# Will this change to a Trainium2 kernel pass its check?

The kernel runs 3 model parts in a row (falcon3, mt5d, qwen306) on the 8 cores of one Trainium2 chip. It is written with Tile and Bass and kept as a source tree under src/, which a build step joins into one file. The check builds it, runs it in the instruction-level simulator with the race detector on, and compares the outputs with a reference. The source before the change passes.

## The change

~~~diff
--- a/src/common/arena.py
+++ b/src/common/arena.py
@@ -15,7 +15,8 @@
     placed = []
     def apart(a, b):
         first, then = (a, b) if a.last < b.first else (b, a)
-        return first.last < then.first and (not slack or first.until + slack * first.margin <= then.since)
+        margin = first.margin if first.margin > 5 else first.margin * slack
+        return first.last < then.first and first.until + margin <= then.since
     for b in sorted(bufs, key=lambda b: (-b.bytes, b.first)):
         at = 0
         for o in sorted((o for o in placed if not apart(o, b)), key=lambda o: o.offset):
@@ -30,10 +31,10 @@
     for b in used:
         b.first, b.last = spans[b.name]
         b.since, b.until = clock[b.first], clock[b.last]
-        b.margin = 15.0 if b.name in lent else 3.0
+        b.margin = 12.0 if b.name in lent else 3.0
         if b.name in loaded:
             b.margin = 0.0
-    for slack in (1.0, 0.8, 0.6, 0.4, 0.2, 0.0):
+    for slack in (1.5, 1.0, 0.6, 0.3, 0.0):
         if solve(used, slack) <= SBUF_BYTES:
             return {b.name: b for b in used}
     raise AssertionError(f"SBUF plan needs {solve(used)} of {SBUF_BYTES} bytes")
--- a/src/falcon3/attention.py
+++ b/src/falcon3/attention.py
@@ -22,6 +22,6 @@
         mm_group(nc, mix[:, e, :], [(v[:, k, e, :], sb[f"f_pt{h}"][:, k, :]) for k in range(h + 1)])
     nc.scalar.copy(sb[f"f_mix{h}"][:], mix[:].rearrange("p e t -> p (e t)"))
     exchange.gather(env, f"mix{h}", sb[f"f_mix{h}"][:])
-    env.weaver.signal(f"mix{h}", 5.0)
+    env.weaver.signal(f"mix{h}", 5.5)
     yield 0.4, 0
 
--- a/src/falcon3/config.py
+++ b/src/falcon3/config.py
@@ -9,8 +9,7 @@
 FIRST = 16
 SEND = (2 * H + H + 2 * FIRST, 2 * H + H)
 class Block:
-    def __init__(self, name, t0, n, banks):
-        self.name, self.t0, self.n, self.banks = name, t0, n, banks
-        self.half, self.at = t0 // H, t0 % H
-BLOCKS = (Block("a", 0, 128, (3, 4)), Block("b", 128, 64, (0, 1)), Block("c", 192, 64, (0, 1)))
+    def __init__(self, name, half, banks):
+        self.name, self.half, self.banks, self.t0, self.n = name, half, banks, half * H, H
+BLOCKS = (Block("a", 0, (3, 4)), Block("b", 1, (0, 1)))
 
--- a/src/falcon3/ffn.py
+++ b/src/falcon3/ffn.py
@@ -20,7 +20,7 @@
         yield 0, 0.4
 def hidden(env, b, i, grain):
     nc, sb = env.nc, env.sb
-    x = sb[f"f_h{b.half}"][:, :, b.at : b.at + b.n]
+    x = sb[f"f_h{b.half}"]
     ps = env.ps.tile([128, 4, b.n], F32, b.banks[i % 2], "gu")
     for j in range(4):
         w, m = ("f_wg", "f_wu")[j // 2] + str(i // 2), (2 * i + j % 2) % 4
@@ -45,9 +45,8 @@
             (nc.vector.tensor_copy if i % 2 else nc.scalar.copy)(y[:, 4 * i : 4 * i + 4, :], ps[:])
         yield cost(c.HT, b.n), 0
 def block(env, b, grain=16, after_tiles=None, after_hidden=None):
-    if b.at == 0:
-        yield f"x1{b.half}"
-        yield from normed(env, b.half)
+    yield f"x1{b.half}"
+    yield from normed(env, b.half)
     for i in range(c.HT // 2):
         yield f"loaded:f_wu{i // 2}1"
         if i >= 2:
--- a/src/falcon3/output.py
+++ b/src/falcon3/output.py
@@ -10,7 +10,7 @@
     exchange.open(env, f"y0g_{b.name}", f"f_y0all_{b.name}")
     own = sb[f"f_y0_{b.name}"]
     y = sum8(env, sb[f"f_yall_{b.name}"], 128, 2 * b.n, 2, "y0")
-    x1 = sb[f"f_res{b.half}"][:, :, b.at : b.at + b.n]
+    x1 = sb[f"f_res{b.half}"][:]
     nc.vector.tensor_tensor(own[:].rearrange("p (m t) -> p m t", m=2), y[:].rearrange("p (m t) -> p m t", m=2), x1, ALU.add)
     exchange.gather(env, f"y0g_{b.name}", own[:])
     env.weaver.signal(f"y0g_{b.name}", 5.5)
--- a/src/falcon3/tasks.py
+++ b/src/falcon3/tasks.py
@@ -44,7 +44,9 @@
     qkv.rope(env, acc, 1)
     yield 0, 2.0
     yield from attention.attend(env, 1)
+    env.weaver.signal("attended")
 def project(env, h):
+    yield "attended"
     yield f"mix{h}"
     yield from oproj.project(env, h)
     if h == 0:
--- a/src/mt5d/attention.py
+++ b/src/mt5d/attention.py
@@ -106,7 +106,7 @@
     sb, s_ = env.sb, b.name
     exchange.open(env, f"m0_{s_}", f"m_mixall0_{s_}")
     if b.split:
-        x0 = sb[b.x0][:, 0:3, :].rearrange("p r (m t) -> p (r m) t", m=2)
+        x0 = sb[b.x0][:, 0:3, :].rearrange("p r (m t) -> p (r m) t", m=2)[:, :, 0 : b.n]
     else:
         x0 = sb[b.x0][:]
     yield from normed(env, b, x0, "mt5d_g_a", bank)
--- a/src/qwen306/cache.py
+++ b/src/qwen306/cache.py
@@ -24,7 +24,6 @@
 def keys(env, bank):
     nc, sb = env.nc, env.sb
     for half in range(2):
-        env.stream.open(f"keys{half}")
         yield f"loaded:q_kn{half}"
         for b in range(0, 8, 2):
             ps = env.ps.tile([128, 2, c.ST, 128], BF16, bank, "kT")
--- a/src/qwen306/plan.py
+++ b/src/qwen306/plan.py
@@ -48,7 +48,7 @@
 def loads(env):
     add, ins = env.stream.add, env.ins
     for b in range(2):
-        add(f"q_kn{b}", cache(ins["qwen306_k_past"])[:, b * 8 : b * 8 + 8], f"keys{b}")
+        add(f"q_kn{b}", cache(ins["qwen306_k_past"])[:, b * 8 : b * 8 + 8], "keys")
     for buf, name in (("q_wq", "w_q"), ("q_wk", "w_k"), ("q_wv", "w_v")):
         add(buf, tiles(ins, name), "qwen")
     for b in range(2):
--- a/src/schedule.py
+++ b/src/schedule.py
@@ -19,20 +19,19 @@
     cache.prepare(env)
 def gate_qwen(env):
     env.stream.open("qwen")
-def ffns(env):
-    yield from ffn.block(env, f.BLOCKS[1], grain=8)
-    yield from ffn.block(env, f.BLOCKS[2], grain=8, after_hidden=gate_qwen)
 def first_block(env):
     exchange.open(env, "s0", "m_firstall")
-    yield from ffn.block(env, f.BLOCKS[0], after_tiles=m_tasks.send_first)
-def outputs(env, b):
-    yield from output.reduce(env, b)
-    yield from output.store(env, b)
+    yield from ffn.block(env, f.BLOCKS[0], after_tiles=m_tasks.send_first, after_hidden=gate_keys)
+def gate_keys(env):
+    env.stream.open("keys")
+def keys(env):
+    cache.rope_matrix(env)
+    yield from cache.keys(env, 2)
 def play(env):
     f_plan.loads(env)
     m_plan.loads(env)
     q_plan.loads(env)
-    a, b, c = f.BLOCKS
+    a, b = f.BLOCKS
     env.weaver.run([
         ("front", f_tasks.front(env, early)),
         ("project0", f_tasks.project(env, 0)),
@@ -41,18 +40,15 @@
         ("short", m_tasks.short(env, 6)),
         ("qwen306", q_tasks.chain(env, 6)),
         ("memory", memory.task(env, 2)),
-        ("ffns", ffns(env)),
-        ("keys", q_keys(env)),
-        ("y0_a", outputs(env, a)),
-        ("y0_b", outputs(env, b)),
+        ("reduce_a", output.reduce(env, a)),
+        ("reduce_b", output.reduce(env, b)),
+        ("ffn_b", ffn.block(env, b, grain=8, after_hidden=gate_qwen)),
+        ("keys", keys(env)),
         ("block_a", m_tasks.block(env, m.BLOCKS["a"], 3)),
         ("block_b", m_tasks.block(env, m.BLOCKS["b"], 3)),
-        ("y0_c", outputs(env, c)),
+        ("store_a", output.store(env, a)),
+        ("store_b", output.store(env, b)),
     ])
-def q_keys(env):
-    yield "loaded:m_wd"
-    cache.rope_matrix(env)
-    yield from cache.keys(env, 2)
 def run(tc, ins, outs):
     with tc.manual_schedule():
         environment.perform(tc, ins, outs, all_bufs(), DECLARED, play)
~~~

## Review

The diff rewrites the placement rule in src/common/arena.py and merges falcon3 blocks b and c, so tiles may share bytes under new margins. Does the rule with slack 0.0 still keep two tiles apart by task order or by modelled time alone?

~~~text
$ cat -n src/common/arena.py | sed -n '1,60p'
1	from concourse import mybir
2	SBUF_BYTES = 207 * 1024
3	BANK = 2048
4	F32, BF16 = mybir.dt.float32, mybir.dt.bfloat16
5	WIDTH = {F32: 4, BF16: 2}
6	class Buf:
7	    def __init__(self, name, shape, dtype):
8	        self.name, self.shape, self.dtype = name, list(shape), dtype
9	        size = WIDTH[dtype]
10	        for n in shape[1:]:
11	            size *= n
12	        self.bytes = -(-size // 32) * 32
13	        self.offset = self.first = self.last = self.since = self.until = self.margin = None
14	def solve(bufs, slack=0.0):
15	    placed = []
16	    def apart(a, b):
17	        first, then = (a, b) if a.last < b.first else (b, a)
18	        return first.last < then.first and (not slack or first.until + slack * first.margin <= then.since)
19	    for b in sorted(bufs, key=lambda b: (-b.bytes, b.first)):
20	        at = 0
21	        for o in sorted((o for o in placed if not apart(o, b)), key=lambda o: o.offset):
22	            if at + b.bytes <= o.offset:
23	                break
24	            at = max(at, o.offset + o.bytes)
25	        b.offset = at
26	        placed.append(b)
27	    return max(b.offset + b.bytes for b in placed)
28	def place(bufs, spans, clock, lent, loaded):
29	    used = [b for b in bufs if b.name in spans]
30	    for b in used:
31	        b.first, b.last = spans[b.name]
32	        b.since, b.until = clock[b.first], clock[b.last]
33	        b.margin = 15.0 if b.name in lent else 3.0
34	        if b.name in loaded:
35	            b.margin = 0.0
36	    for slack in (1.0, 0.8, 0.6, 0.4, 0.2, 0.0):
37	        if solve(used, slack) <= SBUF_BYTES:
38	            return {b.name: b for b in used}
39	    raise AssertionError(f"SBUF plan needs {solve(used)} of {SBUF_BYTES} bytes")
40	class Arena:
41	    def __init__(self, pool, plan):
42	        self.pool, self.plan, self.tiles = pool, plan, {}
43	    def __getitem__(self, name):
44	        if name not in self.tiles:
45	            b = self.plan[name]
46	            self.tiles[name] = self.pool.tile(b.shape, b.dtype, name=name, offset=b.offset)
47	        return self.tiles[name]
48	class Banks:
49	    def __init__(self, pool):
50	        self.pool, self.count = pool, 0
51	    def tile(self, shape, dtype, bank, name="ps"):
52	        self.count += 1
53	        return self.pool.tile(list(shape), dtype, name=f"{name}_{self.count}", offset=bank * BANK)
~~~

arena.py lines 16 to 18 keep tiles apart by task-step order plus a time margin, and the margin for lent tiles now survives slack 0.0; lines 36 to 39 raise on overflow. In the diff src/schedule.py calls env.weaver.run, and src/falcon3/tasks.py calls env.weaver.signal. How does the weaver, whose module is likely src/common/weave.py, choose steps, treat awaited signals and detect a stall?

~~~text
$ cat -n src/common/weave.py | sed -n '1,70p'
1	class Weaver:
2	    def __init__(self, env):
3	        self.env, self.now, self.step, self.events, self.log, self.taken = env, 0.0, 0, {}, [], set()
4	    def signal(self, name, delay=0.0):
5	        assert name not in self.events, name
6	        self.events[name] = None
7	        self._raised.append((name, delay))
8	    def unlock(self, name):
9	        self.taken.remove(name)
10	    def spawn(self, generator):
11	        self._spawned.append(generator)
12	    def ready_at(self, task):
13	        at = task["at"]
14	        if task["need"] is not None and task["need"].startswith("lock:"):
15	            at = float("inf") if task["need"][5:] in self.taken else at
16	        elif task["need"] is not None:
17	            when = self.events.get(task["need"])
18	            at = float("inf") if when is None else max(at, when)
19	        return at
20	    def run(self, tasks):
21	        live = [dict(name=name, gen=gen, at=0.0, need=None) for name, gen in tasks]
22	        while live:
23	            ready = [t for t in live if self.ready_at(t) <= self.now]
24	            if not ready:
25	                at = min(self.ready_at(t) for t in live)
26	                assert at < float("inf"), f"tasks wait for ever: {[(t['name'], t['need']) for t in live]}"
27	                self.now = at
28	                continue
29	            task = ready[0]
30	            if task["need"] is not None and task["need"].startswith("lock:"):
31	                self.taken.add(task["need"][5:])
32	            task["need"], self._raised, self._spawned = None, [], []
33	            self.step += 1
34	            self.env.begin(self.step)
35	            begun = self.now
36	            said = next(task["gen"], None)
37	            done = said is None
38	            said = said or (0.0, 0.0)
39	            if isinstance(said, str):
40	                task["need"] = said
41	            else:
42	                self.now += said[0]
43	                task["at"] = self.now + said[1]
44	            place = next((i for i, t in enumerate(live) if t is task), 0)
45	            for generator in self._spawned:
46	                live.insert(place, dict(name=task["name"] + "+", gen=generator, at=self.now, need=None))
47	            for name, delay in self._raised:
48	                self.events[name] = self.now + delay
49	            if done:
50	                live.remove(task)
51	            self.log.append((round(begun, 2), task["name"], said))
52	        return self.now
~~~

weave.py lines 23 to 29 run the first ready task in list order, and lines 25 to 26 assert when all tasks wait on unraised names; semaphores are not in these lines. src/falcon3/tasks.py now raises "attended" and makes project wait on it. What does the front wait for before that signal?

~~~text
$ cat -n src/falcon3/tasks.py | sed -n '1,70p'
1	from src.common import consts, exchange, gains
2	from src.falcon3 import attention, oproj, plan, prep, qkv
3	def front(env, extra):
4	    nc = env.nc
5	    env.stream.open("x")
6	    plan.load_small(env)
7	    nc.scalar.preload_act_table_set("natural_log_exp_and_others")
8	    consts.build(env)
9	    env.ranks()
10	    plan.load_own(env)
11	    gains.load(env)
12	    consts.causal(nc, env.sb["f_mask"][:], 128)
13	    extra(env)
14	    nc.vector.tensor_copy(env.sb["f_ga32"][:], env.sb["f_ga"][:])
15	    acc = qkv.accumulators(env)
16	    prep.transposed(env, 0)
17	    prep.transposed(env, 1)
18	    prep.squares(env, 0)
19	    prep.squares(env, 1)
20	    qkv.project(env, acc, 0)
21	    prep.transposed(env, 2)
22	    qkv.project(env, acc, 1)
23	    prep.transposed(env, 3)
24	    prep.squares(env, 2)
25	    prep.squares(env, 3)
26	    prep.stats(env)
27	    qkv.project(env, acc, 2)
28	    prep.tables(env)
29	    qkv.project(env, acc, 3)
30	    for h in range(2):
31	        exchange.open(env, f"mix{h}", f"f_mixall{h}")
32	        exchange.open(env, f"x1{h}", f"f_xall{h}")
33	    yield 14.0, 0
34	    qkv.rope(env, acc, 0)
35	    qkv.values(env, acc, 0)
36	    yield 2.2, 0
37	    at = attention.attend(env, 0)
38	    yield next(at)
39	    env.rank_pe()
40	    qkv.values(env, acc, 1)
41	    prep.own(env)
42	    gains.build(env, 7)
43	    yield from at
44	    qkv.rope(env, acc, 1)
45	    yield 0, 2.0
46	    yield from attention.attend(env, 1)
47	def project(env, h):
48	    yield f"mix{h}"
49	    yield from oproj.project(env, h)
50	    if h == 0:
51	        env.stream.wait_for("f_xall0")
52	        env.stream.open("ffn")
53	        env.stream.open("mt5d")
~~~

In tasks.py lines 33 to 46 the front waits on no name of its own before "attended", barring waits inside attend, which these lines do not show; line 51 makes the stream wait for f_xall0. The diff replaces groups keys0 and keys1 by "keys". Where are stream groups opened, added and waited for, and which modules hold lent, loaded, gains and rope_matrix?

~~~text
$ grep -rnE 'stream\.|class Stream|lent|loaded|gains\.|rope_matrix|BLOCKS|DECLARED|"attended"|wait_for' src
src/schedule.py:13:DECLARED = ("f_mixall0", "f_mixall1", "f_xall0", "f_xall1")
src/schedule.py:15:    return consts.bufs() + gains.bufs() + f_plan.bufs() + m_plan.bufs() + q_plan.bufs()
src/schedule.py:17:    for b in m.BLOCKS.values():
src/schedule.py:21:    env.stream.open("qwen")
src/schedule.py:23:    yield from ffn.block(env, f.BLOCKS[1], grain=8)
src/schedule.py:24:    yield from ffn.block(env, f.BLOCKS[2], grain=8, after_hidden=gate_qwen)
src/schedule.py:27:    yield from ffn.block(env, f.BLOCKS[0], after_tiles=m_tasks.send_first)
src/schedule.py:35:    a, b, c = f.BLOCKS
src/schedule.py:48:        ("block_a", m_tasks.block(env, m.BLOCKS["a"], 3)),
src/schedule.py:49:        ("block_b", m_tasks.block(env, m.BLOCKS["b"], 3)),
src/schedule.py:53:    yield "loaded:m_wd"
src/schedule.py:54:    cache.rope_matrix(env)
src/schedule.py:58:        environment.perform(tc, ins, outs, all_bufs(), DECLARED, play)
src/qwen306/plan.py:49:    add, ins = env.stream.add, env.ins
src/qwen306/attention.py:12:    yield from norm(env, env.sb["q_h"][:], x, gains.of(env, gain), c.K, c.B, c.D, tmp, bank)
src/qwen306/attention.py:15:    yield "loaded:q_wv"
src/qwen306/attention.py:28:        nc.vector.scalar_tensor_tensor(sb["q_qk"][:, cols], ps[:, cols], gains.of(env, name), r[:, cols], ALU.mult, ALU.mult)
src/qwen306/attention.py:51:    yield "loaded:q_v1"
src/qwen306/cache.py:19:def rope_matrix(env):
src/qwen306/cache.py:21:    cos, sin = gains.of(env, "qwen306_cos"), gains.of(env, "qwen306_sin")
src/qwen306/cache.py:27:        env.stream.open(f"keys{half}")
src/qwen306/cache.py:28:        yield f"loaded:q_kn{half}"
src/qwen306/blocks.py:26:    yield "loaded:q_wu"
src/qwen306/blocks.py:33:    yield "loaded:q_wd"
src/qwen306/tasks.py:22:    yield "loaded:q_wo"
src/common/arena.py:28:def place(bufs, spans, clock, lent, loaded):
src/common/arena.py:33:        b.margin = 15.0 if b.name in lent else 3.0
src/common/arena.py:34:        if b.name in loaded:
src/common/stream.py:4:class Stream:
src/common/stream.py:6:        self.env, self.waiting, self.count, self.free_at, self.loaded = env, [], 0, 0.0, set()
src/common/stream.py:15:    def wait_for(self, name):
src/common/stream.py:20:        self.loaded.add(name)
src/common/stream.py:27:        env.weaver.events[f"loaded:{name}"] = self.free_at + LATENCY
src/common/rehearsal.py:33:        self.step, self.spans, self.lent, self.loaded = 0, {}, set(), set()
src/common/env.py:16:            self.sb.lent.add(src.buffer)
src/common/env.py:35:    plan = place(bufs, recorder.spans, clock, recorder.lent, env.stream.loaded)
src/mt5d/config.py:21:BLOCKS = {
src/mt5d/plan.py:19:    for b in c.BLOCKS.values():
src/mt5d/plan.py:50:    add, ins = env.stream.add, env.ins
src/mt5d/memory.py:6:    yield "loaded:m_mem"
(63 lines in all)
~~~

The grep shows src/qwen306/cache.py line 21 reading gains.of inside rope_matrix, and src/schedule.py line 53 waiting for loaded:m_wd, which the diff removes. rope_matrix therefore runs at the first turn of keys. weave.py line 29 gives that turn once earlier tasks are unready. What does rope_matrix read and write?

~~~text
$ cat -n src/qwen306/cache.py | sed -n '1,60p'
1	from concourse import mybir
2	from src.common import consts, gains
3	from src.common.arena import BF16
4	from src.common.pe import transpose
5	from src.qwen306 import config as c
6	ALU = mybir.AluOpType
7	def prepare(env):
8	    nc, sb = env.nc, env.sb
9	    rot = sb["q_rot"][:]
10	    consts.diagonal(nc, rot, 128, -1.0, ahead=-64)
11	    nc.gpsimd.affine_select(out=rot, in_=rot, pattern=[[-1, 128]], compare_op=ALU.not_equal, fill=1.0, base=64, channel_multiplier=1)
12	    nc.gpsimd.memset(sb["q_maskT"][:], 0.0)
13	    nc.gpsimd.affine_select(
14	        out=sb["q_maskT"][:], in_=sb["q_maskT"][:], pattern=[[-4, 4], [-1, 16], [0, 2]],
15	        compare_op=ALU.is_equal, fill=consts.OFF, base=0, channel_multiplier=1,
16	    )
17	    nc.gpsimd.memset(sb["q_qb"][:], 0.0)
18	    nc.gpsimd.memset(sb["q_qf"][:], 0.0)
19	def rope_matrix(env):
20	    nc, sb = env.nc, env.sb
21	    cos, sin = gains.of(env, "qwen306_cos"), gains.of(env, "qwen306_sin")
22	    nc.vector.tensor_scalar(sb["q_rot"][:], sb["q_rot"][:], sin, None, ALU.mult)
23	    nc.vector.scalar_tensor_tensor(sb["q_rope"][:], sb["ident32"][:], cos, sb["q_rot"][:], ALU.mult, ALU.add)
24	def keys(env, bank):
25	    nc, sb = env.nc, env.sb
26	    for half in range(2):
27	        env.stream.open(f"keys{half}")
28	        yield f"loaded:q_kn{half}"
29	        for b in range(0, 8, 2):
30	            ps = env.ps.tile([128, 2, c.ST, 128], BF16, bank, "kT")
31	            for i in range(2):
32	                for s in range(c.ST):
33	                    transpose(env, ps[:, i, s, :], sb[f"q_kn{half}"][:, b + i, s, :])
34	            for i, copy in enumerate((nc.vector.tensor_copy, nc.scalar.copy)):
35	                copy(sb[f"q_kT{half}"][:, b + i, :], ps[:, i].rearrange("p s e -> p (s e)"))
36	            yield 8 * 0.06, 0.9
37	    env.weaver.signal("keys")
~~~

tasks.py line 42 calls gains.build in the front, after the first yield of attend(env, 0) on line 38, and line 11 calls gains.load. What tile does gains.of return, which instruction writes it, and in which of load and build?

~~~text
$ cat -n src/common/gains.py | sed -n '1,60p'
1	from src.common.arena import BF16, F32, Buf
2	from src.common.pe import transpose
3	ROWS = (
4	    ("falcon3_g_m", 2), ("mt5d_g_a", 6), ("mt5d_g_c", 6), ("mt5d_g_m", 6),
5	    ("qwen306_g_a", 8), ("qwen306_g_m", 8), ("qwen306_g_qn", 1), ("qwen306_g_kn", 1),
6	    ("qwen306_cos", 1), ("qwen306_sin", 1),
7	)
8	TOTAL = sum(n for _, n in ROWS)
9	def bufs():
10	    return [Buf("gain_rows", [TOTAL, 128], BF16), Buf("gains", [128, TOTAL], F32)]
11	def load(env):
12	    at = 0
13	    for name, n in ROWS:
14	        if name in ("qwen306_cos", "qwen306_sin"):
15	            for half in (slice(0, 64), slice(64, 128)):
16	                env.nc.sync.dma_start(out=env.sb["gain_rows"][at : at + 1, half], in_=env.ins[name][:, :])
17	        else:
18	            env.nc.sync.dma_start(out=env.sb["gain_rows"][at : at + n, :], in_=env.ins[name].rearrange("(k p) -> k p", p=128))
19	        at += n
20	def build(env, bank):
21	    ps = env.ps.tile([128, TOTAL], BF16, bank, "gains")
22	    transpose(env, ps[:], env.sb["gain_rows"][:], rows=TOTAL)
23	    env.nc.vector.tensor_copy(env.sb["gains"][:], ps[:])
24	def of(env, name):
25	    at = 0
26	    for other, n in ROWS:
27	        if other == name:
28	            return env.sb["gains"][:, at : at + n]
29	        at += n
30	    raise KeyError(name)
~~~

weave.py lines 40 to 43 let a task give way on a name or on a pause given as second number, and tasks.py line 38 passes on the first yield of attend(env, 0). Does that first yield carry a pause or a name, so that keys may run before tasks.py line 42?

~~~text
$ cat -n src/falcon3/attention.py | sed -n '1,30p'
1	from src.common import exchange
2	from src.common.arena import BF16, F32
3	from src.common.pe import mm_group, transpose
4	from src.common.softmax import softmax
5	def attend(env, h):
6	    nc, sb = env.nc, env.sb
7	    rows, keys = slice(h * 128, (h + 1) * 128), (h + 1) * 128
8	    s = env.ps.tile([128, keys], F32, 4 + h, "s")
9	    for e in range(2):
10	        nc.tensor.matmul(s[:], lhsT=sb["f_qk"][:, e, 0, rows], rhs=sb["f_qk"][:, e, 1, 0:keys], start=e == 0, stop=False)
11	    nc.tensor.matmul(s[:, rows], lhsT=sb["ident"][:], rhs=sb["f_mask"][:], start=False, stop=True)
12	    yield 0.5, 0.2
13	    yield from softmax(env, sb[f"f_p{h}"][:], s[:], sb["f_stat"][:, 4 + 4 * h : 7 + 4 * h], keys)
14	    pt = env.ps.tile([128, h + 1, 128], BF16, 6, "pt")
15	    for k in range(h + 1):
16	        transpose(env, pt[:, k, :], sb[f"f_p{h}"][:, k * 128 : (k + 1) * 128])
17	    nc.vector.tensor_copy(sb[f"f_pt{h}"][:], pt[:])
18	    yield 0.2, 0.5
19	    mix = env.ps.tile([128, 2, 128], F32, 7, "mix")
20	    v = sb["f_v"][:].rearrange("p k (q e) -> p k e q", e=2)
21	    for e in range(2):
22	        mm_group(nc, mix[:, e, :], [(v[:, k, e, :], sb[f"f_pt{h}"][:, k, :]) for k in range(h + 1)])
23	    nc.scalar.copy(sb[f"f_mix{h}"][:], mix[:].rearrange("p e t -> p (e t)"))
24	    exchange.gather(env, f"mix{h}", sb[f"f_mix{h}"][:])
25	    env.weaver.signal(f"mix{h}", 5.0)
26	    yield 0.4, 0
~~~

attention.py line 12 answers it: attend gives way with 0.5 and a pause of 0.2, so the front stops before gains.build (tasks.py line 42), while rope_matrix (cache.py lines 21 to 23) reads gains written at gains.py line 23. Open hazards: this early read, arena overlap, the keys gate, the attended cycle. Does the task chain, ahead of keys, spend time first?

~~~text
$ cat -n src/qwen306/tasks.py | sed -n '1,50p'
1	from concourse import mybir
2	from src.common import exchange
3	from src.common.exchange import sum8
4	from src.qwen306 import attention, blocks
5	from src.qwen306 import config as c
6	ALU = mybir.AluOpType
7	def take(env, bank):
8	    nc, sb = env.nc, env.sb
9	    total = sum8(env, sb["m_yall_s"], 128, 96, bank, "y1")[:].rearrange("p (k t) -> p k t", k=6)
10	    nc.vector.tensor_copy(sb["q_x"][:, 0:6, :], total)
11	    nc.scalar.copy(sb["q_x"][:, 6:8, :], total[:, 0:2, :])
12	    yield 0.5, 0.3
13	def chain(env, bank):
14	    yield "m2_s"
15	    yield from take(env, bank)
16	    exchange.open(env, "q0", "q_recv0")
17	    yield from attention.normed(env, env.sb["q_x"][:], "qwen306_g_a", bank)
18	    yield from attention.project(env, bank)
19	    yield "keys"
20	    yield from attention.attend(env, bank)
21	    exchange.open(env, "q1", "q_recv1")
22	    yield "loaded:q_wo"
23	    yield from blocks.shared_sum(env, 0, env.sb["q_x1"][:], env.sb["q_wo"], env.sb["q_mix"], c.G, env.sb["q_x"][:], bank)
24	    yield from blocks.ffn(env, bank)
25	    yield from blocks.output(env, bank)
~~~

The hunk of src/schedule.py lists short, from m_tasks, ahead of keys, and weave.py line 29 picks the first ready task. If short spent 0.2 or more on its first turn, the front would be ready again and build gains before keys. What does short give way on first?

~~~text
$ cat -n src/mt5d/tasks.py | sed -n '1,60p'
1	from concourse import mybir
2	from src.common import exchange
3	from src.common.exchange import sum8
4	from src.mt5d import attention, ffn, prepare
5	from src.mt5d import config as c
6	ALU = mybir.AluOpType
7	def block(env, b, bank):
8	    prepare.zeros(env, b)
9	    yield f"y0g_{b.name}"
10	    yield from attention.self_attention(env, b, bank)
11	    yield from attention.cross_attention(env, b, bank)
12	    exchange.open(env, f"m2_{b.name}", f"m_yall_{b.name}")
13	    yield from ffn.shares(env, b, bank)
14	    yield from ffn.output(env, b, bank)
15	def send_first(env):
16	    y = env.sb["f_y_a"][:].rearrange("p r (m t) -> p (r m) t", m=2)
17	    env.nc.vector.tensor_copy(env.sb["m_first"][:].rearrange("p (k t) -> p k t", k=c.K), y[:, 0 : c.K, 0:16])
18	    exchange.gather(env, "s0", env.sb["m_first"][:])
19	    env.weaver.signal("s0", 5.0)
20	def short(env, bank):
21	    nc, sb, b = env.nc, env.sb, c.BLOCKS["s"]
22	    prepare.zeros(env, b)
23	    yield "s0"
24	    total = sum8(env, sb["m_firstall"], 128, 96, bank, "x0")
25	    first = sb["f_xall0"][:, 0:3, 384:416].rearrange("p r (m t) -> p r m t", m=2)
26	    x0 = sb["m_x0_s"][:].rearrange("p (r m) t -> p r m t", m=2)
27	    nc.vector.tensor_tensor(x0, total[:].rearrange("p (r m t) -> p r m t", r=3, m=2), first, ALU.add)
28	    yield 0.4, 0.3
29	    yield from attention.self_attention(env, b, bank)
30	    yield from attention.cross_attention(env, b, bank)
31	    exchange.open(env, "m2_s", "m_yall_s")
32	    yield from ffn.shares(env, b, bank)
33	    exchange.gather(env, "m2_s", sb["m_y_s"][:].rearrange("p r k -> p (r k)"))
34	    env.weaver.signal("m2_s", 4.5)
~~~

The hunk of src/schedule.py puts reduce_a and reduce_b ahead of keys, both from output.reduce, where an earlier 0.2 of spent time would let the front resume. On which name or time does reduce give way at its first turn?

~~~text
$ cat -n src/falcon3/output.py | sed -n '1,40p'
1	from concourse import mybir
2	from src.common import exchange
3	from src.common.arena import BF16
4	from src.common.exchange import sum8
5	from src.common.pe import cost, transpose
6	ALU = mybir.AluOpType
7	def reduce(env, b):
8	    nc, sb = env.nc, env.sb
9	    yield f"y0s_{b.name}"
10	    exchange.open(env, f"y0g_{b.name}", f"f_y0all_{b.name}")
11	    own = sb[f"f_y0_{b.name}"]
12	    y = sum8(env, sb[f"f_yall_{b.name}"], 128, 2 * b.n, 2, "y0")
13	    x1 = sb[f"f_res{b.half}"][:, :, b.at : b.at + b.n]
14	    nc.vector.tensor_tensor(own[:].rearrange("p (m t) -> p m t", m=2), y[:].rearrange("p (m t) -> p m t", m=2), x1, ALU.add)
15	    exchange.gather(env, f"y0g_{b.name}", own[:])
16	    env.weaver.signal(f"y0g_{b.name}", 5.5)
17	    yield cost(8, 2 * b.n), 0
18	def store(env, b):
19	    nc, sb = env.nc, env.sb
20	    yield f"y0g_{b.name}"
21	    tiles = sb[f"f_y0all_{b.name}"][:].rearrange("p r (m t) -> p (r m) t", m=2)
22	    out = sb[f"f_out_{b.name}"]
23	    for i in range(2):
24	        ps = env.ps.tile([b.n, 8, 128], BF16, 2, "nat")
25	        for k in range(8):
26	            transpose(env, ps[:, k, :], tiles[:, i * 8 + k, :])
27	        (nc.scalar.copy if i else nc.vector.tensor_copy)(out[:, i * 1024 : (i + 1) * 1024], ps[:].rearrange("p k n -> p (k n)"))
28	        yield 8 * 0.06, 1.0
29	    nc.sync.dma_start(out=env.outs[0][b.t0 : b.t0 + b.n, :], in_=out[:])
~~~

Each of these lets go at once on a name: qwen306/tasks.py line 14, mt5d/tasks.py line 23, output.py line 9; none yields a time first. The earlier grep showed src/mt5d/memory.py line 6 waiting for loaded:m_mem. Is that the first yield of memory, and to which stream group does m_mem belong, so that it cannot be ready near the pause?

~~~text
$ grep -rnE 'm_mem"|def task|yield "loaded|"mt5d"|"memory"|add\(' src/mt5d
src/mt5d/plan.py:5:        Buf("m_mem", [128, c.SK, c.D], BF16),
src/mt5d/plan.py:56:            add(f"{name}{i}", v[at : at + 128], "mt5d")
src/mt5d/plan.py:57:    for buf, name in (("m_wq", "w_q"), ("m_wk", "w_k"), ("m_wv", "w_v"), ("m_mem", "mem"), ("m_wck", "w_ck"), ("m_wcv", "w_cv")):
src/mt5d/plan.py:58:        add(buf, tiles(name), "mt5d")
src/mt5d/plan.py:60:    add("m_wcq", tiles("w_cq"), "mt5d")
src/mt5d/plan.py:63:        add(buf, tiles(name), "mt5d")
src/mt5d/memory.py:4:def task(env, bank):
src/mt5d/memory.py:6:    yield "loaded:m_mem"
src/mt5d/memory.py:10:            transpose(env, ps[:, k, :], sb["m_mem"][:, s, k * 128 : (k + 1) * 128])
src/mt5d/memory.py:14:    yield "loaded:m_wck"
src/mt5d/memory.py:21:    yield "loaded:m_wcv"
src/mt5d/memory.py:27:    env.weaver.signal("memory")
src/mt5d/attention.py:113:    yield "loaded:m_wv"
src/mt5d/attention.py:115:    yield "loaded:m_wo1"
src/mt5d/attention.py:133:    yield "loaded:m_wcq"
src/mt5d/attention.py:134:    yield "memory"
src/mt5d/attention.py:136:    yield "loaded:m_wco1"
src/mt5d/ffn.py:13:    yield "loaded:m_wd"
~~~

The grep of stream lines named src/common/stream.py lines 4 to 27, where loaded events are set, and the diff moves both key loads into one group "keys" opened by gate_keys. When does opening a group raise the loaded event?

~~~text
$ cat -n src/common/stream.py | sed -n '1,45p'
1	RING = 8
2	RATE = 0.3e6
3	LATENCY = 2.5
4	class Stream:
5	    def __init__(self, env):
6	        self.env, self.waiting, self.count, self.free_at, self.loaded = env, [], 0, 0.0, set()
7	        self.ring = [env.tc.alloc_semaphore(f"stream{i}") for i in range(RING)]
8	    def add(self, name, source, gate="start"):
9	        self.waiting.append((name, source, gate))
10	    def open(self, gate):
11	        for name, source, g in self.waiting:
12	            if g == gate:
13	                self.issue(name, source)
14	        self.waiting = [w for w in self.waiting if w[2] != gate]
15	    def wait_for(self, name):
16	        sync = self.env.nc.sync
17	        sync.keepalive_nop([sync.lower_ap(self.env.sb[name][:])])
18	    def issue(self, name, source):
19	        env = self.env
20	        self.loaded.add(name)
21	        sem = self.ring[self.count % RING]
22	        self.count += 1
23	        tile = env.sb[name]
24	        with env.tc.tile_critical(done={(sem, 16): [tile]}):
25	            env.nc.sync.dma_start(out=tile[:], in_=source).then_inc(sem, 16)
26	        self.free_at = max(self.free_at, env.weaver.now) + env.sizes[name] * 128 / RATE
27	        env.weaver.events[f"loaded:{name}"] = self.free_at + LATENCY
~~~

The stream lines answer it: stream.py lines 10 to 14 raise a loaded event at opening of its group, and m_mem is in group mt5d, opened at tasks.py line 53, after "attended" in the changed file. So no task between the front and keys spends time on its first turn. The arena total and the race margins were not computed and stay open. What does the check report?

## Verdict

1. The change drops the wait for loaded:m_wd in front of rope_matrix, so the first turn of keys calls it at once, before the first yield of cache.keys.
2. rope_matrix (cache.py lines 21 to 23) reads the cos and sin columns of gains on the vector engine. Their writer is gains.py line 23, called from tasks.py line 42.
3. Before, m_wd was awaited. It likely lies in group mt5d, opened at tasks.py line 53 after project 0, hence after mix0 and gains.build.
4. Now the front stops at tasks.py line 38, since attention.py line 12 yields 0.5 and a pause of 0.2. weave.py lines 23 to 29 then run the other tasks in list order. Those ahead of keys give way on names: project on "attended", short on s0, chain on m2_s, memory on loaded:m_mem (mt5d not yet open), reduce on y0s, and the ffn blocks on x1. weave.py line 40 adds no time for a name, so keys gets its turn before line 42.
5. rope_matrix is emitted ahead of the write of gains, so it reads an unwritten tile.
6. The attended cycle: lines 33 to 46 of tasks.py show no wait on project, although softmax was not read. The keys gate follows the hidden part of block a; ffn.py was not read.
7. Open: whether arena.py's lent margin of 12.0 overflows SBUF, and whether smaller margins allow a race. The early read weighs most.

Forecast: bad read.

## The check

~~~text
tile_stack_falcon3_mt5d_qwen306.py: 37 modules, 1500 lines
E   concourse.bass_interp.WorkerFailure: Worker process crashed during simulation: 1 (exit code 1), 2 (exit code 1), 3 (exit code 1), 4 (exit code 1), 5 (exit code 1), 6 (exit code 1), 7 (exit code 1), 8 (exit code 1)
E   Worker 1 raised RuntimeError: Attempt to read data for sbuf tensor gains_493 (id: 58) accessed memory that's uninitialized [len(self.mem_ids) = 229]
E   caused by RuntimeError: in instruction I-494: OpDebugInfo(OpDebugInfoData { op_name: None, tensorizer_id: None, filename: Some("tile_stack_falcon3_mt5d_qwen306.py"), lineno: Some(1224), bass_funcname: Some("qwen306_cache__rope_matrix"), kernel_name: Some("test_tile_stack_falcon3_mt5d_qwen306:timed_kernel"), 
E   (The other workers' errors are in this exception's `raised`, and on stderr.)
1 failed
~~~

## Finding the cause

The run answers it: a read of uninitialized gains_493 in rope_matrix, as traced. One possible cure is a wait ahead of rope_matrix; the gate "keys" is opened through after_hidden of ffn.block. At which point does ffn.block call after_hidden, and does its first turn wait on a name?

~~~text
$ cat -n src/falcon3/ffn.py | sed -n '1,80p'
1	from concourse import mybir
2	from src.common import exchange
3	from src.common.arena import F32
4	from src.common.gate import silu_gate
5	from src.common.norm import column_sums, inv_rms
6	from src.common.pe import cost, mm_group
7	from src.falcon3 import config as c
8	ALU = mybir.AluOpType
9	def normed(env, h):
10	    nc, sb = env.nc, env.sb
11	    x, r = sb[f"f_xall{h}"], sb[f"f_r{h}"]
12	    ps = env.ps.tile([128, c.H], F32, 2, "r")
13	    column_sums(env, ps[:], [x[:, core, 2 * c.H : 3 * c.H] for core in range(8)])
14	    inv_rms(env, r[:], ps[:], c.D)
15	    yield cost(8, c.H), 0.9
16	    for k in range(0, c.KT, 2):
17	        src = x[:, k // 2, 0 : 2 * c.H].rearrange("p (m t) -> p m t", m=2)
18	        row = r[:].unsqueeze(1).to_broadcast([128, 2, c.H])
19	        (nc.gpsimd if k % 6 == 4 else nc.vector).tensor_tensor(sb[f"f_h{h}"][:, k : k + 2, :], src, row, ALU.mult)
20	        yield 0, 0.4
21	def hidden(env, b, i, grain):
22	    nc, sb = env.nc, env.sb
23	    x = sb[f"f_h{b.half}"]
24	    ps = env.ps.tile([128, 4, b.n], F32, b.banks[i % 2], "gu")
25	    for j in range(4):
26	        w, m = ("f_wg", "f_wu")[j // 2] + str(i // 2), (2 * i + j % 2) % 4
27	        cols = slice(m * 128, (m + 1) * 128)
28	        for k in range(c.KT):
29	            nc.tensor.matmul(ps[:, j, :], lhsT=sb[f"{w}{k // 8}"][:, k % 8, cols], rhs=x[:, k, :], start=k == 0, stop=k == c.KT - 1)
30	            if (k + 1) % grain == 0:
31	                yield cost(grain, b.n), 0
32	    env.weaver.spawn(gate(env, b, i, ps))
33	def gate(env, b, i, ps):
34	    t = env.sb[f"f_t_{b.name}"][:, i % 2]
35	    yield from silu_gate(env, env.sb[f"f_hid_{b.name}"][:, 2 * i : 2 * i + 2, :], ps[:, 0:2, :], ps[:, 2:4, :], t, 2 * b.n)
36	    env.weaver.signal(f"hid_{b.name}{i}")
37	def down(env, b, i, grain):
38	    nc, sb = env.nc, env.sb
39	    hid = sb[f"f_hid_{b.name}"]
40	    y = sb[f"f_y_{b.name}"][:].rearrange("p r (m t) -> p (r m) t", m=2)
41	    ps = env.ps.tile([128, 4, b.n], F32, b.banks[i % 2], "down")
42	    for j in range(4):
43	        mm_group(nc, ps[:, j, :], [(sb[f"f_wd{i}"][:, k, j * 128 : j * 128 + 128], hid[:, k, :]) for k in range(c.HT)])
44	        if j == 3:
45	            (nc.vector.tensor_copy if i % 2 else nc.scalar.copy)(y[:, 4 * i : 4 * i + 4, :], ps[:])
46	        yield cost(c.HT, b.n), 0
47	def block(env, b, grain=16, after_tiles=None, after_hidden=None):
48	    yield f"x1{b.half}"
49	    yield from normed(env, b.half)
50	    for i in range(c.HT // 2):
51	        yield f"loaded:f_wu{i // 2}1"
52	        if i >= 2:
53	            yield f"hid_{b.name}{i - 2}"
54	        yield from hidden(env, b, i, grain)
55	    if after_hidden:
56	        after_hidden(env)
57	    exchange.open(env, f"y0s_{b.name}", f"f_yall_{b.name}")
58	    yield f"hid_{b.name}{c.HT // 2 - 1}"
59	    for i in range(4):
60	        yield f"loaded:f_wd{i}"
61	        yield from down(env, b, i, grain)
62	        if b.name == "a" and i == 1:
63	            yield 0, 0.3
64	            after_tiles(env)
65	    exchange.spread(env, f"y0s_{b.name}", env.sb[f"f_y_{b.name}"][:].rearrange("p r f -> p (r f)"))
66	    env.weaver.signal(f"y0s_{b.name}", 6.0)
~~~

The changed src/schedule.py is now in place and its whole task list was not printed before. Where exactly do keys, gate_keys and first_block stand?

~~~text
$ cat -n src/schedule.py | sed -n '1,60p'
1	from src.common import consts, env as environment, exchange, gains
2	from src.falcon3 import config as f
3	from src.falcon3 import ffn, output
4	from src.falcon3 import plan as f_plan
5	from src.falcon3 import tasks as f_tasks
6	from src.mt5d import config as m
7	from src.mt5d import memory, prepare
8	from src.mt5d import plan as m_plan
9	from src.mt5d import tasks as m_tasks
10	from src.qwen306 import cache
11	from src.qwen306 import plan as q_plan
12	from src.qwen306 import tasks as q_tasks
13	DECLARED = ("f_mixall0", "f_mixall1", "f_xall0", "f_xall1")
14	def all_bufs():
15	    return consts.bufs() + gains.bufs() + f_plan.bufs() + m_plan.bufs() + q_plan.bufs()
16	def early(env):
17	    for b in m.BLOCKS.values():
18	        prepare.mask(env, b)
19	    cache.prepare(env)
20	def gate_qwen(env):
21	    env.stream.open("qwen")
22	def first_block(env):
23	    exchange.open(env, "s0", "m_firstall")
24	    yield from ffn.block(env, f.BLOCKS[0], after_tiles=m_tasks.send_first, after_hidden=gate_keys)
25	def gate_keys(env):
26	    env.stream.open("keys")
27	def keys(env):
28	    cache.rope_matrix(env)
29	    yield from cache.keys(env, 2)
30	def play(env):
31	    f_plan.loads(env)
32	    m_plan.loads(env)
33	    q_plan.loads(env)
34	    a, b = f.BLOCKS
35	    env.weaver.run([
36	        ("front", f_tasks.front(env, early)),
37	        ("project0", f_tasks.project(env, 0)),
38	        ("ffn_a", first_block(env)),
39	        ("project1", f_tasks.project(env, 1)),
40	        ("short", m_tasks.short(env, 6)),
41	        ("qwen306", q_tasks.chain(env, 6)),
42	        ("memory", memory.task(env, 2)),
43	        ("reduce_a", output.reduce(env, a)),
44	        ("reduce_b", output.reduce(env, b)),
45	        ("ffn_b", ffn.block(env, b, grain=8, after_hidden=gate_qwen)),
46	        ("keys", keys(env)),
47	        ("block_a", m_tasks.block(env, m.BLOCKS["a"], 3)),
48	        ("block_b", m_tasks.block(env, m.BLOCKS["b"], 3)),
49	        ("store_a", output.store(env, a)),
50	        ("store_b", output.store(env, b)),
51	    ])
52	def run(tc, ins, outs):
53	    with tc.manual_schedule():
54	        environment.perform(tc, ins, outs, all_bufs(), DECLARED, play)
~~~

The changed tasks.py raises "attended" after attend(env, 1), later than gains.build, while weave.py line 47 records raised names. Do the changed lines hold that order, with nothing that waits on keys in front of the signal?

~~~text
$ cat -n src/falcon3/tasks.py | sed -n '30,60p'
30	    for h in range(2):
31	        exchange.open(env, f"mix{h}", f"f_mixall{h}")
32	        exchange.open(env, f"x1{h}", f"f_xall{h}")
33	    yield 14.0, 0
34	    qkv.rope(env, acc, 0)
35	    qkv.values(env, acc, 0)
36	    yield 2.2, 0
37	    at = attention.attend(env, 0)
38	    yield next(at)
39	    env.rank_pe()
40	    qkv.values(env, acc, 1)
41	    prep.own(env)
42	    gains.build(env, 7)
43	    yield from at
44	    qkv.rope(env, acc, 1)
45	    yield 0, 2.0
46	    yield from attention.attend(env, 1)
47	    env.weaver.signal("attended")
48	def project(env, h):
49	    yield "attended"
50	    yield f"mix{h}"
51	    yield from oproj.project(env, h)
52	    if h == 0:
53	        env.stream.wait_for("f_xall0")
54	        env.stream.open("ffn")
55	        env.stream.open("mt5d")
~~~

The cure will order rope_matrix by a weaver name, so q_rope, first written there, will be live from that step on, while q_rot is live from cache.prepare (cache.py line 9) on; arena.py lines 31 to 32 take the first and last step of each tile. Which lines read or write q_rot, q_rope and the gains tile?

~~~text
$ grep -rnE 'q_rot"|q_rope"|"gains"|gains\.(of|build|load)|"keys"' src
src/schedule.py:26:    env.stream.open("keys")
src/schedule.py:46:        ("keys", keys(env)),
src/qwen306/plan.py:20:        Buf("q_rot", [128, 128], F32),
src/qwen306/plan.py:21:        Buf("q_rope", [128, 128], BF16),
src/qwen306/plan.py:51:        add(f"q_kn{b}", cache(ins["qwen306_k_past"])[:, b * 8 : b * 8 + 8], "keys")
src/qwen306/attention.py:12:    yield from norm(env, env.sb["q_h"][:], x, gains.of(env, gain), c.K, c.B, c.D, tmp, bank)
src/qwen306/attention.py:28:        nc.vector.scalar_tensor_tensor(sb["q_qk"][:, cols], ps[:, cols], gains.of(env, name), r[:, cols], ALU.mult, ALU.mult)
src/qwen306/attention.py:31:    nc.tensor.matmul(turned[:], lhsT=sb["q_rope"][:], rhs=sb["q_qk"][:], start=True, stop=True)
src/qwen306/cache.py:9:    rot = sb["q_rot"][:]
src/qwen306/cache.py:21:    cos, sin = gains.of(env, "qwen306_cos"), gains.of(env, "qwen306_sin")
src/qwen306/cache.py:22:    nc.vector.tensor_scalar(sb["q_rot"][:], sb["q_rot"][:], sin, None, ALU.mult)
src/qwen306/cache.py:23:    nc.vector.scalar_tensor_tensor(sb["q_rope"][:], sb["ident32"][:], cos, sb["q_rot"][:], ALU.mult, ALU.add)
src/qwen306/cache.py:36:    env.weaver.signal("keys")
src/qwen306/tasks.py:19:    yield "keys"
src/common/gains.py:10:    return [Buf("gain_rows", [TOTAL, 128], BF16), Buf("gains", [128, TOTAL], F32)]
src/common/gains.py:21:    ps = env.ps.tile([128, TOTAL], BF16, bank, "gains")
src/common/gains.py:23:    env.nc.vector.tensor_copy(env.sb["gains"][:], ps[:])
src/common/gains.py:28:            return env.sb["gains"][:, at : at + n]
src/mt5d/attention.py:12:    yield from banks_of(env, b, norm(env, out, x, gains.of(env, gain), c.K, b.n, c.D, tmp, bank))
src/falcon3/oproj.py:17:    gain = gains.of(env, "falcon3_g_m")
src/falcon3/tasks.py:11:    gains.load(env)
src/falcon3/tasks.py:42:    gains.build(env, 7)
~~~

The grep shows rope_matrix at cache.py line 21 as the reader ahead of gains.py line 23, which tasks.py line 42 calls, and tasks.py line 47 raises "attended" later than that call. Several tasks may wait on one name, since weave.py lines 16 to 18 just look it up. Does a wait on "attended" ahead of rope_matrix cure the read?

The message names gains_493, uninitialized when instruction I-494 in rope_matrix reads it. The front gives way at tasks.py line 38, because attention.py line 12 yields a pause of 0.2, and gains.build comes after that, at tasks.py line 42. The tasks listed between the front and keys give way on names at their first turn, and weave.py lines 39 to 43 add no time for a name, so keys gets its turn inside the pause. schedule.py line 28 then emits rope_matrix, whose cache.py line 22 reads gains before gains.py line 23 writes them. The change set it off by dropping the wait for loaded:m_wd in front of rope_matrix.

~~~diff
--- a/src/schedule.py
+++ b/src/schedule.py
@@ -25,6 +25,7 @@
 def gate_keys(env):
     env.stream.open("keys")
 def keys(env):
+    yield "attended"
     cache.rope_matrix(env)
     yield from cache.keys(env, 2)
 def play(env):
~~~

The read of gains in rope_matrix will come after the write of gains.py line 23, so the uninitialized read should go away. The check will likely pass; the open risks are the SBUF total and a race under the new margins, since the arena plan shifts with the later first use of gains.

~~~text
tile_stack_falcon3_mt5d_qwen306.py: 37 modules, 1501 lines
Relative error of output 0 in the simulator: 4.362e-03
Relative error of output 1 in the simulator: 7.114e-03
Relative error of output 2 in the simulator: 7.183e-03
1 passed
~~~

## Why

In the changed src/schedule.py, keys called cache.rope_matrix on its first turn, because the wait for loaded:m_wd was gone. The front gives way at src/falcon3/tasks.py line 38, since src/falcon3/attention.py line 12 yields a pause of 0.2, while gains.build stands at line 42. In that pause keys got its turn, so src/qwen306/cache.py line 22 was emitted ahead of the write of gains at src/common/gains.py line 23. The first run stopped at an uninitialized read of gains_493 in rope_matrix; with one line added, a wait on "attended", which is raised after gains.build, the kernel passed. In these runs rope_matrix failed with no awaited name ahead of it, and held behind loaded:m_wd in the source before the change and behind "attended" in the version that passed.

Read before the verdict: src/common/arena.py:1-60, src/common/weave.py:1-70, src/falcon3/tasks.py:1-70, src/qwen306/cache.py:1-60, src/common/gains.py:1-60, src/falcon3/attention.py:1-30, src/qwen306/tasks.py:1-50, src/mt5d/tasks.py:1-60, src/falcon3/output.py:1-40, src/common/stream.py:1-45.
